# Will this change to a Trainium2 kernel pass its check?

The kernel runs 3 model parts in a row (olmo, olmoed, whisper) on the 8 cores of one Trainium2 chip. It is written with Tile and Bass and kept as a source tree under src/, which a build step joins into one file. The check builds it, runs it in the instruction-level simulator with the race detector on, and compares the outputs with a reference. The source before the change passes.

## The change

~~~diff
--- a/src/common/arena.py
+++ b/src/common/arena.py
@@ -35,18 +35,20 @@
     def __init__(self, arena, index, banks, stream, credits):
         self.arena, self.tc, self.nc, self.consts = arena, arena.tc, arena.nc, arena.consts
         self.index, self.banks, self.axis = index, dict(zip("UV", banks)), AXIS_X
-        self.stream, self.credits, self.line = stream, credits, arena.line
+        self.stream, self.credits = stream, credits
     def sb(self, name, shape, dtype=BF16):
         return self.arena.sb(f"{name}.{self.index}", shape, dtype)
     def bank(self, which, shape, dtype=F32):
         return self.arena.bank(self.banks[which], shape, dtype)
-    def close(self, i=0):
-        part = self.line.exchange.parts[i]
-        self.line.exchange.close(i)
-        for name, tile in part.items():
-            if name in self.credits:
-                probe = self.arena.sb("probe", [1, 1], F32)
-                self.stream.allow(self.credits[name], self.nc.gpsimd.tensor_copy(probe[:], first(tile)))
+    @property
+    def phase(self):
+        return self.arena.line.phase
+    def close(self, name):
+        tile = self.phase[name]
+        self.phase.close(name)
+        if name in self.credits:
+            probe = self.arena.sb("probe", [1, 1], F32)
+            self.stream.allow(self.credits[name], self.nc.gpsimd.tensor_copy(probe[:], first(tile)))
 def first(tile):
     ap = tile[:1]
     while len(ap.shape) > 2:
--- a/src/common/exchange.py
+++ b/src/common/exchange.py
@@ -2,31 +2,28 @@
 ROWS = "R p f -> S p R f"
 ON_ROWS = "R p f -> S (R p) f"
 SPREAD = "R t S c -> S t R c"
-class Exchange:
+class Phase:
     def __init__(self, tc, parts):
-        self.parts, self.incs, self.left = parts, [0] * len(parts), len(parts)
-        outs = [t[:] for part in parts for t in part.values()]
+        self.parts, self.incs, self.left = parts, dict.fromkeys(parts, 0), set(parts)
+        outs = [t[:] for tiles in parts.values() for t in tiles]
         self.context = tc.collective(replica_groups=GROUPS, shared_outs=outs, sems=len(parts))
         self.handle = self.context.__enter__()
+        self.sems = dict(zip(parts, self.handle.sems))
     def __getitem__(self, name):
-        return next(part[name] for part in self.parts if name in part)
-    def _send(self, name, out, mine, **pattern):
-        i = next(i for i, part in enumerate(self.parts) if name in part)
-        self.incs[i] += self.handle.remote_dma_broadcast_einops(out, mine, remote_sem=self.handle.sems[i], **pattern)
-    def gather(self, name, mine, pattern):
-        self._send(name, self[name][:], mine, repeat=pattern)
+        return self.parts[name][0]
+    def gather(self, name, mine, pattern, i=0):
+        self.incs[name] += self.handle.remote_dma_broadcast_einops(self.parts[name][i][:], mine, remote_sem=self.sems[name], repeat=pattern)
     def spread(self, name, mine, pattern, rows):
-        self._send(name, self[name][:rows], mine, rearrange=pattern)
-    def close(self, i=0):
-        self.handle.wait_inc(self.handle.sems[i], self.incs[i], acquire=[t[:] for t in self.parts[i].values()])
-        self.left -= 1
+        self.incs[name] += self.handle.remote_dma_broadcast_einops(self[name][:rows], mine, remote_sem=self.sems[name], rearrange=pattern)
+    def close(self, name):
+        self.handle.wait_inc(self.sems[name], self.incs[name], acquire=[t[:] for t in self.parts[name]])
+        self.left.remove(name)
         if not self.left:
             self.context.__exit__(None, None, None)
 class Line:
     def __init__(self, tc):
-        self.tc, self.exchange = tc, None
-    def expect(self, *parts):
-        assert self.exchange is None or not self.exchange.left, "the last exchange is still open"
-        self.exchange = Exchange(self.tc, parts)
-        return self.exchange
+        self.tc, self.phase = tc, None
+    def open(self, parts):
+        assert self.phase is None or not self.phase.left, f"still open: {self.phase.left}"
+        self.phase = Phase(self.tc, parts)
 
--- a/src/common/heads.py
+++ b/src/common/heads.py
@@ -15,6 +15,8 @@
     for k in range(16):
         nc.tensor.matmul(bank[:], hT[:, k, :], w[k], start=k == 0, stop=k == 15)
     w.done()
+def parts(lane, pages):
+    return [[lane.sb("ss_all", [CORES * 2 * len(pages), P], F32)]] + [[lane.arena.sb(p, [P, CORES, 2 * P])] for p in pages]
 class Heads:
     def __init__(self, lane, cfg, tables, kT, values):
         self.lane, self.cfg, self.tables, self.kT, self.values = lane, cfg, tables, kT, values
@@ -45,16 +47,15 @@
         nc.tensor.matmul(rows[:], self.ss[:], c.ident32[:], start=True, stop=True)
         mine = lane.sb("ss_rows", [2 * n, P], F32)
         nc.scalar.copy(mine[:], rows[:])
-        x = lane.line.exchange
-        x.gather("ss", mine[:], ON_ROWS)
-        lane.close()
+        x, ss = lane.phase, self.names[0]
+        x.gather(ss, mine[:], ON_ROWS)
+        lane.close(ss)
         qT = self.turn("qT", [self.rot[g][:, h, :] for g in range(n) for h in range(2)])
         self.qT = lane.sb("qT", [P, 2 * n, P])
         nc.vector.tensor_copy(self.qT[:], qT[:])
         yield 500, self.cfg.gap
         total = self.bank("row", [P, 2 * n])
-        nc.tensor.matmul(total[:], x["ss"][:], c.pick[2 * n][:], start=True, stop=True)
-        lane.line.expect(*({f"mix{g}": lane.arena.sb(p, [P, CORES, 2 * P])} for g, p in enumerate(self.mix_pages)))
+        nc.tensor.matmul(total[:], x[ss][:], c.pick[2 * n][:], start=True, stop=True)
         f, self.scales = lane.sb("factors", [P, 2 * n], F32), lane.sb("scales", [P, 2, n], F32)
         inverse_root(lane, f[:], total[:], 2048, self.cfg.eps)
         if self.r is not None:
@@ -108,10 +109,10 @@
         nc.scalar.activation(recip[:], sums[:], ACT.Ln)
         nc.scalar.activation(recip[:], recip[:], ACT.Exp, scale=-1.0)
         nc.vector.tensor_tensor(mixT[:], mix[:], recip[:], op=ALU.mult)
-        x = lane.line.exchange
-        x.gather(f"mix{g}", mixT[:].rearrange("p h t -> p (h t)"), ROWS)
-        lane.close(g)
-        return x[f"mix{g}"][:].rearrange("p r (h t) -> p (r h) t", h=2)
+        x, name = lane.phase, self.names[1 + g]
+        x.gather(name, mixT[:].rearrange("p h t -> p (h t)"), ROWS)
+        lane.close(name)
+        return x[name][:].rearrange("p r (h t) -> p (r h) t", h=2)
     def out_project(self, g, heads, wo):
         y = self.bank(f"y{g}", [P, 2, P])
         for m in range(2):
@@ -119,9 +120,8 @@
                 self.nc.tensor.matmul(y[:, m, :], wo[k][:, m * P : (m + 1) * P], heads[:, k, :], start=k == 0, stop=k == 15)
         wo.done()
         return y
-    def run(self, x, w, mix_pages, r=None, before=None):
-        self.mix_pages, n = mix_pages, 2 * self.n
-        self.lane.line.expect({"ss": self.lane.sb("ss_all", [CORES * n, P], F32)})
+    def run(self, x, w, names, r=None, before=None):
+        self.names = names
         yield from self.project(x, w, r, before)
         yield from self.norm_factors()
         yield from self.weigh()
--- a/src/common/layout.py
+++ b/src/common/layout.py
@@ -2,7 +2,7 @@
 SLOT_BYTES = 8192
 SLOTS = 16
 FIXED = [("ident", 256), ("mask", 256), ("ones", 256), ("ones32", 512), ("ident32", 512), ("scalars", 32), ("probe", 32), ("pick_2", 32), ("pick_4", 32)]
-FIXED += [("vec_1", 128), ("vec_2", 352), ("mem_kT", 4608), ("mem_v", 3840)]
+FIXED += [("vec_1", 128), ("vec_2", 352), ("mem_kT", 4608), ("mem_v", 3840), ("sums_x", 768)]
 FIXED += [(f"{k}_{i}", 1024) for i in range(3) for k in ("cos_table", "sin_table")]
 FIXED += [("kT_1", 1024), ("kT_2", 512)] + [(f"values_{i}", 512) for i in range(3)] + [("own", 1024), ("own_out", 512), ("gates", 32)]
 ROT = [("rot_0", 1024), ("rot_1", 1024), ("qT", 1024)]
@@ -28,23 +28,23 @@
 ]
 SMALL = [
     [("ss_all", 512), ("rows_0", 512), ("rows_1", 512), ("ss", 32), ("factors", 32), ("scales", 32), ("top", 32), ("r", 32), ("factor", 32)],
-    [("rows_0", 512), ("all_sums", 768), ("top", 32), ("merge_top", 96), ("merge_sum", 96), ("merge_w", 160), ("merge_s", 160), ("merge_r", 96)],
+    [("rows_0", 512), ("top", 32), ("merge_top", 96), ("merge_sum", 96), ("merge_w", 160), ("merge_s", 160), ("merge_r", 96)],
 ]
 GLU = [("clamped", 1024), ("sig", 1024), ("pre", 1024), ("hid", 512), ("hidT_0", 512), ("hidT_1", 512)]
 PAGES = [
-    ["x_nat_0", "mix_all_0", "rs_out_0", "mix_all_2", "rs_out_2", "nat_2", "rs_out_3"],
-    ["x_nat_1", "mix_all_1", "rs_out_1", "nat_0"],
-    ["y_all_0", "rs_in_0", "h_all_2"],
-    ["y_all_1", "rs_in_1", "nat_1"],
-    ["y2_all_0", "rs_in_2"],
-    ["y2_all_1", "out_all"],
+    ["x_nat_0", "mix_all_0", "rs_in_0", "rs_out_2", "nat_2", "rs_out_3"],
+    ["x_nat_1", "mix_all_1", "y2_all_0", "rs_in_2"],
+    ["y_all_0", "mix_all_2", "nat_0"],
+    ["y_all_1", "h_all_2"],
+    ["rs_in_1", "nat_1"],
+    ["y2_all_1"],
     [["xT_1"]],
     [],
-    ["hT_2", "x4T"],
+    ["rs_out_0", "hT_2", "rs_out_1", "x4T"],
 ]
 OVER_PAGES = {
-    1: [("mix_all_3", 4608), ("x_all_3", 3072), ("ln_t", 1920), ("ln_h", 1920), ("partials", 5440)],
-    6: [("bias_v", 640), ("q_self", 960), ("q_cross", 960), ("own_3", 768), ("rs_in_3", 4096)],
+    1: [("mix_all_3", 4608), ("x_all_c", 3072), ("x_all_m", 3072), ("partials", 5440), ("sums_c", 768), ("sums_m", 768)],
+    6: [("bias_v", 640), ("q_self", 960), ("q_cross", 960), ("own_3", 768), ("ln_t", 1920), ("ln_h", 1920)],
     8: [("cos_raw", 384), ("sin_raw", 384), ("gain_rows", 2048), ("vec_rows_1", 256), ("vec_rows_2", 256), ("bias_cv", 640)],
 }
 def build_plan():
--- a/src/common/norms.py
+++ b/src/common/norms.py
@@ -14,19 +14,20 @@
     row = lane.sb(f"row_{tile}", [1, P], F32)
     nc.scalar.copy(row[:], total[:])
     return row
-def own_part(lane, page, tile=0):
-    return {f"own{tile}": lane.arena.sb(page, [P, CORES, 2 * P]), f"rows{tile}": lane.sb(f"rows_{tile}", [CORES, P], F32)}
-def send_own(lane, own, squares, tile=0):
-    x = lane.line.exchange
-    x.gather(f"own{tile}", own[:].rearrange("p m t -> p (m t)"), ROWS)
-    x.gather(f"rows{tile}", square_row(lane, squares, tile)[:], ON_ROWS)
-    lane.close(tile)
-    return x[f"own{tile}"][:].rearrange("p r (m t) -> p (r m) t", m=2), x[f"rows{tile}"]
-def send_scaled(lane, y, gain, tile=0):
+def own_part(lane, page, row):
+    return [lane.arena.sb(page, [P, CORES, 2 * P]), lane.sb(f"rows_{row}", [CORES, P], F32)]
+def send_own(lane, name, own, squares, tile=0):
+    x = lane.phase
+    x.gather(name, own[:].rearrange("p m t -> p (m t)"), ROWS)
+    x.gather(name, square_row(lane, squares, tile)[:], ON_ROWS, 1)
+    lane.close(name)
+    every, rows = x.parts[name]
+    return every[:].rearrange("p r (m t) -> p (r m) t", m=2), rows
+def send_scaled(lane, name, y, gain, tile=0):
     yg = lane.sb(f"yg_{tile}", [P, 2, P])
     for m in range(2):
         lane.nc.vector.tensor_scalar(yg[:, m, :], y[:, m, :], gain[:, m : m + 1], None, op0=ALU.mult)
-    return send_own(lane, yg, y[:], tile)
+    return send_own(lane, name, yg, y[:], tile)
 def add_normed(lane, every, rows, eps, x):
     nc = lane.nc
     total = lane.bank("V", [P, P])
--- a/src/common/reduce.py
+++ b/src/common/reduce.py
@@ -1,14 +1,15 @@
 from src.common.consts import CORES, P
 from src.common.exchange import SPREAD
-def send_partials(lane, accs, mine, page, tokens=P):
-    nc = lane.nc
-    x = lane.line.expect({"partials": lane.arena.sb(page, [P, CORES, 256])})
+def partials_part(arena, page):
+    return [arena.sb(page, [P, CORES, 256])]
+def send_partials(lane, name, accs, mine, tokens=P):
+    nc, x = lane.nc, lane.phase
     flat = mine[:].rearrange("t s c -> t (s c)")
     for n, acc in enumerate(accs):
         (nc.vector.tensor_copy if n % 2 else nc.scalar.copy)(flat[:tokens, n * 512 : n * 512 + acc.shape[1]], acc[:tokens])
-    x.spread("partials", mine[:tokens], SPREAD, tokens)
-    lane.close()
-    return x["partials"]
+    x.spread(name, mine[:tokens], SPREAD, tokens)
+    lane.close(name)
+    return x[name]
 def sum_received(lane, every, tokens=P):
     y = lane.bank("U", [P, 2, tokens])
     for m in range(2):
--- a/src/olmo/config.py
+++ b/src/olmo/config.py
@@ -10,6 +10,6 @@
 GAP_FEED = 600
 GAP_SEND, GAP_SETTLE = 8500, 8500
 CREDIT = 16
-CREDITS = {"own0": 9}
-SETTLE_CREDITS = {"partials": 2, "own0": 4}
+CREDITS = {"y_0": 9}
+SETTLE_CREDITS = {"sum_0": 2, "y2_0": 4}
 
--- a/src/olmo/stages.py
+++ b/src/olmo/stages.py
@@ -1,9 +1,9 @@
 from src.common.consts import CORES, P
 from src.common.glu import glu
-from src.common.heads import Heads
+from src.common.heads import Heads, parts
 from src.common.norms import add_normed, own_part, send_scaled
 from src.common.order import chain
-from src.common.reduce import send_partials, sum_received
+from src.common.reduce import partials_part, send_partials, sum_received
 from src.common.transpose import to_channels, to_natural
 from src.olmo import config
 def load_x(arena, w, g):
@@ -16,16 +16,19 @@
         self.x = arena.sb("xT_1", [P, 16, 2 * P])
     def tile(self, g):
         return self.x[:, :, g * P : (g + 1) * P]
+    def parts(self):
+        lane = self.lane
+        heads = parts(lane, ("mix_all_0", "mix_all_1"))
+        return dict(zip(("ss", "mix_0", "mix_1"), heads)) | {f"y_{g}": own_part(lane, f"y_all_{g}", g) for g in range(2)}
     def attend(self, nats, w, tables, values, aside):
         arena, lane, gain = self.arena, self.lane, "olmo_g_a2"
         turn = lambda g: to_channels(arena, config.TURN_BANKS, nats[g], self.tile(g))
         yield from turn(0)
         heads = Heads(lane, config.HEADS, tables, arena.sb("kT_1", [P, 2, 2 * P]), values)
-        mixes = yield from heads.run(self.x, w, ("mix_all_0", "mix_all_1"), before=lambda g: g and chain(turn(1), aside))
-        lane.line.expect(own_part(lane, "y_all_0", 0), own_part(lane, "y_all_1", 1))
+        mixes = yield from heads.run(self.x, w, ("ss", "mix_0", "mix_1"), before=lambda g: g and chain(turn(1), aside))
         sent = []
         for g in range(2):
-            sent.append(send_scaled(lane, heads.out_project(g, mixes[g], w["o"]), self.vec[gain], g))
+            sent.append(send_scaled(lane, f"y_{g}", heads.out_project(g, mixes[g], w["o"]), self.vec[gain], g))
             yield 3500, config.GAP_OUT * g
         self.second = sent[1]
         add_normed(lane, *sent[0], config.EPS, self.tile(0))
@@ -39,13 +42,14 @@
     def feed(self, blocks, gap):
         self.accs = []
         yield from glu(self.arena, self.x, [lambda b=b: b for b in blocks], self.accs, gap=gap)
+    def parts(self, lane):
+        g = self.g
+        return {f"sum_{g}": partials_part(self.arena, f"rs_in_{g}"), f"y2_{g}": own_part(lane, f"y2_all_{g}", 0)}
     def send(self, lane):
-        self.received = send_partials(lane, self.accs, self.arena.sb(f"rs_out_{self.g}", [P, CORES, 256]), f"rs_in_{self.g}")
+        self.received = send_partials(lane, f"sum_{self.g}", self.accs, self.arena.sb(f"rs_out_{self.g}", [P, CORES, 256]))
         yield 0, config.GAP_SEND
     def settle(self, lane):
-        y = sum_received(lane, self.received)
-        lane.line.expect(own_part(lane, f"y2_all_{self.g}"))
-        sent = send_scaled(lane, y, self.vec["olmo_g_m2"])
+        sent = send_scaled(lane, f"y2_{self.g}", sum_received(lane, self.received), self.vec["olmo_g_m2"])
         yield 1800, config.GAP_SETTLE
         add_normed(lane, *sent, config.EPS, self.x)
         yield 300, 1000
--- a/src/olmoed/config.py
+++ b/src/olmoed/config.py
@@ -5,7 +5,7 @@
 LANE_BANKS = (6, 7)
 EXPERTS = 4
 GAP_SEND = 4000
-CREDITS = {"ss": 3, "mix0": 2, "own0": 26, "partials": 0}
+CREDITS = {"ss_2": 3, "mix_2": 2, "h": 26, "sum_2": 0}
 GAP = 300
 WAIT = 2700
 
--- a/src/olmoed/stages.py
+++ b/src/olmoed/stages.py
@@ -1,9 +1,9 @@
 import concourse.bass as bass
 from src.common.consts import ACT, ALU, CORES, F32, P
 from src.common.glu import glu
-from src.common.heads import Heads
+from src.common.heads import Heads, parts
 from src.common.norms import inverse_root, own_part, send_own
-from src.common.reduce import send_partials, sum_received
+from src.common.reduce import partials_part, send_partials, sum_received
 from src.olmoed import config, plan
 def scaled_input(arena, x, gain):
     h = arena.sb("hT_2", [P, 16, P])
@@ -33,19 +33,23 @@
         self.arena, self.lane, self.vec = arena, lane, vec
         self.weights = plan.attention_weights(stream, w)
         self.blocks = plan.expert_blocks(stream, w, config.EXPERTS)
+    def parts(self):
+        lane = self.lane
+        return dict(zip(("ss_2", "mix_2"), parts(lane, ("mix_all_2",)))) | {"h": own_part(lane, "h_all_2", 1)}
+    def late_parts(self):
+        return {"sum_2": partials_part(self.arena, "rs_in_2")}
     def attend(self, x, table, values, pid):
         arena, lane, nc, vec = self.arena, self.lane, self.lane.nc, self.vec
         h, kT = scaled_input(arena, x, vec["olmoed_g_a"]), arena.sb("kT_2", [P, 2, P])
         heads = Heads(lane, config.HEADS, [lambda: table], kT, values)
-        (mix,) = yield from heads.run(h, self.weights, ("mix_all_2",), input_factor(lane, x))
-        lane.line.expect(own_part(lane, "h_all_2"))
+        (mix,) = yield from heads.run(h, self.weights, ("ss_2", "mix_2"), input_factor(lane, x))
         y = heads.out_project(0, mix, self.weights["o"])
         self.own = own = arena.sb("own", [P, 2, P], F32)
         nc.vector.tensor_tensor(own[:], x[:, bass.ds(pid * 2, 2), :], y[:], op=ALU.add)
         h = lane.sb("yg_0", [P, 2, P])
         for m in range(2):
             nc.vector.tensor_scalar(h[:, m, :], own[:, m, :], vec["olmoed_g_m"][:, m : m + 1], None, op0=ALU.mult)
-        self.h, self.rows = send_own(lane, h, own[:])
+        self.h, self.rows = send_own(lane, "h", h, own[:])
         yield 3500, config.GAP_SEND
     def experts(self, gates):
         arena, lane = self.arena, self.lane
@@ -56,7 +60,7 @@
         yield from glu(arena, self.h, self.blocks, self.accs, r, lambda u: factor[:, u // 2 : u // 2 + 1], gap=config.GAP)
     def send(self):
         lane = self.lane
-        self.received = send_partials(lane, self.accs, self.arena.sb("rs_out_2", [P, CORES, 256]), "rs_in_2")
+        self.received = send_partials(lane, "sum_2", self.accs, self.arena.sb("rs_out_2", [P, CORES, 256]))
         yield 0, 3500
     def settle(self):
         y = sum_received(self.lane, self.received)
--- a/src/schedule.py
+++ b/src/schedule.py
@@ -52,17 +52,27 @@
             made.append(table(2))
             yield 300, 0
         first = olmo.Layer(arena, lane(0, olmo_config.LANE_BANKS, olmo_config.CREDITS), vec)
+        line = arena.line
+        line.open(first.parts())
         side = weave(first.attend(x_nat, weights, [lambda: table(0), lambda: table(1)], values[:2], aside()), memory.fill())
         a, b = (olmo.TokenTile(first, g) for g in range(2))
+        def open_next():
+            line.open(a.parts(lanes[0]) | block.parts() | b.parts(lanes[1]))
+            yield 300, 0
         lanes = [lane(i, olmo_config.SETTLE_BANKS, c) for i, c in enumerate((olmo_config.SETTLE_CREDITS, {}))]
-        finish(weave(a.feed(blocks, olmo_config.GAP_FEED), chain(first.attend_second(), side or ())))
+        lanes = [lane(i, olmo_config.SETTLE_BANKS, c) for i, c in enumerate((olmo_config.SETTLE_CREDITS, {}))]
+        feed = a.feed(blocks, olmo_config.GAP_FEED)
+        finish(weave(feed, chain(first.attend_second(), open_next(), side or ())))
         side = weave(chain(a.send(lanes[0]), a.settle(lanes[0])), b.feed(blocks, 0))
         finish(weave(block.attend(a.x, made[0], values[2:], pid), side))
         pause = lambda: iter([(olmoed_config.WAIT, 0)])
         stores = [olmo.store(arena, t, g, outs[0], (6, 7)) for g, t in enumerate((a, b))]
         last = whisper.Block(arena, lane(1, whisper_config.BANKS, whisper_config.CREDITS), stream, w3, vec3)
         last.load()
-        side = chain(b.send(lanes[1]), pause(), b.settle(lanes[1]), *stores)
+        def open_last():
+            line.open(block.late_parts() | last.first_parts())
+            yield 300, 0
+        side = chain(b.send(lanes[1]), pause(), b.settle(lanes[1]), open_last(), *stores)
         finish(weave(block.experts(gates), side))
         whisper_plan.add_vectors(vec3, w3, whisper_plan.own_columns(nc.sync))
         vec3.load(nc.sync)
@@ -73,6 +83,7 @@
         nat = arena.sb("nat_2", [P, 2048])
         warm = warmth(arena, 5, made[0][0][:].rearrange("p h a e -> p (h a e)"))
         weave(last.enter(mine), warm)
+        line.open(last.parts())
         side = chain(to_natural(arena, (4,), last.input, nat), warm)
         weave(last.attend(), side)
         nc.scalar.dma_start(out=outs[1], in_=nat[:])
--- a/src/whisper/block.py
+++ b/src/whisper/block.py
@@ -1,11 +1,11 @@
 from src.common.consts import F32, P
 from src.whisper import config as c
 from src.whisper import plan
-from src.whisper.cross import cross_attention, expect_partials, merge
-from src.whisper.ffn import feed, finish, split_own
-from src.whisper.norm import expect_own, layer_norm, send_own
+from src.whisper.cross import cross_attention, merge, merge_part
+from src.whisper.ffn import feed, finish, parts, split_own
+from src.whisper.norm import layer_norm, own_part, send_own
 from src.whisper.project import accumulate, add_own
-from src.whisper.selfattn import expect_heads, project_heads, self_attention
+from src.whisper.selfattn import heads_part, project_heads, self_attention
 class Block:
     def __init__(self, arena, lane, stream, w, vec):
         self.arena, self.lane, self.nc, self.stream, self.w = arena, lane, arena.nc, stream, w
@@ -15,6 +15,7 @@
         at = plan.own_columns(self.nc.sync)
         self.wt = {k: s.k_tiles(w[f"w_{k}"]) for k in ("q", "k", "v")}
         self.wt["o"] = plan.self_out(s, w["w_o"], at)
+        self.slot = s.scratch([P, 16, 256])
         self.wt["cq"] = s.k_tiles(w["w_cq"])
         self.wt["co"] = plan.cross_out(s, w["w_co"], at)
         self.wt |= {k: s.k_tiles(w[f"w_{k}"]) for k in ("up", "down")}
@@ -25,46 +26,46 @@
         nc.sync.dma_start(out=self.bias_v[:], in_=self.w["b_v"].partition_broadcast(P))
         for q in (self.q_self, self.q_cross):
             nc.gpsimd.memset(q[:], 0.0)
-    def send(self, x):
-        x, self.sums = send_own(self.lane, x)
+    def first_parts(self):
+        return {"x": own_part(self.lane, "x4T", P, "sums_x")}
+    def parts(self):
+        arena, out = self.arena, {"heads": heads_part(self.arena), "merge": merge_part(self.arena)}
+        return out | {k: own_part(self.lane, f"x_all_{k}", c.T, f"sums_{k}") for k in ("c", "m")} | parts(self.slot[0])
+    def send(self, name, x):
+        x, self.sums = send_own(self.lane, name, x)
         self.x = x[:, : c.KT, : c.T]
         return x
-    def send_own(self):
+    def send_own(self, name):
         x = self.lane.sb("x", [P, 2, c.T])
         self.nc.vector.tensor_copy(x[:], self.own[:])
-        self.send(x)
+        self.send(name, x)
     def enter(self, mine):
-        expect_own(self.lane, "x4T", P)
-        self.input = self.send(mine)
+        self.input = self.send("x", mine)
         self.own = self.arena.sb("own_3", [P, 2, c.T], F32)
         self.nc.vector.tensor_copy(self.own[:], mine[:, :, : c.T])
         yield 300, 3000
     def attend(self):
         lane, nc, v = self.lane, self.nc, self.vec
-        expect_heads(lane)
         h = layer_norm(lane, self.x, self.sums, v("g_a"), v("b_a"))
         yield 300, 2400
         heads = yield from self_attention(lane, h, self.wt, {"q": v("b_q"), "k": v("b_k")}, self.bias_v, self.q_self, (0, 1, 2, 3, 7))
         y = yield from project_heads(lane, heads, self.wt["o"])
-        expect_own(lane, "x_all_3", c.T)
         for k in ("q", "k", "v"):
             self.wt[k].done()
         add_own(nc, self.own, y, v("b_o"))
-        self.send_own()
+        self.send_own("c")
         yield 1500, 3000
     def cross(self, memory):
         lane, v = self.lane, self.vec
-        expect_partials(lane)
         h = layer_norm(lane, self.x, self.sums, v("g_c"), v("b_c"))
         yield 300, 2400
         partial = yield from cross_attention(lane, h, self.wt["cq"], v("b_cq"), self.q_cross, memory)
         mixed = yield from merge(lane, partial)
-        expect_own(lane, "x_all_3", c.T)
         y = lane.bank("U", [P, 2, c.T])
         accumulate(self.nc, y, [(self.wt["co"][k], mixed[:, k, :]) for k in range(c.KT)])
         self.wt["co"].done()
         add_own(self.nc, self.own, y, v("b_co"))
-        self.send_own()
+        self.send_own("m")
         yield 2000, 3000
     def feed(self, out):
         lane, v = self.lane, self.vec
--- a/src/whisper/config.py
+++ b/src/whisper/config.py
@@ -11,5 +11,5 @@
 BANKS = (6, 7)
 MEMORY_BANKS = (6, 7)
 PARTS = ((0, 128), (128, 128), (256, 64))
-CREDITS = {"sums": 4, "heads": 1, "partials": 1}
+CREDITS = {"x": 5, "heads": 1, "c": 4, "merge": 1}
 
--- a/src/whisper/cross.py
+++ b/src/whisper/cross.py
@@ -43,14 +43,14 @@
     nc.vector.tensor_copy(partial[:, :WORDS].bitcast(BF16).rearrange("t (h e) -> t h e", h=c.HEADS), out[:])
     yield 5000, 0
     return partial
-def expect_partials(lane):
-    lane.line.expect({"partials": lane.arena.sb("partials", [c.T, CORES, WORDS + 2 * c.HEADS], F32)})
+def merge_part(arena):
+    return [arena.sb("partials", [c.T, CORES, WORDS + 2 * c.HEADS], F32)]
 def merge(lane, partial):
     nc, T, arena, H = lane.nc, c.T, lane.arena, c.HEADS
-    x = lane.line.exchange
-    every = x["partials"]
-    x.gather("partials", partial[:], ROWS)
-    lane.close()
+    x = lane.phase
+    every = x["merge"]
+    x.gather("merge", partial[:], ROWS)
+    lane.close("merge")
     yield 0, 3000
     pairs = every[:].rearrange("t (g b) w -> t g b w", b=2)
     sums, low = pairs[:, :, :, WORDS : WORDS + H], pairs[:, :, :, WORDS + H :]
--- a/src/whisper/ffn.py
+++ b/src/whisper/ffn.py
@@ -3,6 +3,8 @@
 from src.common.reduce import send_partials
 from src.whisper import config as c
 HID = 5
+def parts(slot):
+    return {"sum_3": [slot[:, :CORES, :]], "out": [slot[: c.T, CORES:, :]]}
 def hidden(lane, h, w, bias):
     nc, out = lane.nc, lane.arena.bank(4, [P, HID, c.T])
     for f in range(HID):
@@ -23,7 +25,7 @@
         for n, a in enumerate(accs):
             nc.tensor.matmul(a[:], hid[:, f, :], w["down"][f][:, n * 512 : n * 512 + a.shape[1]], start=f == 0, stop=f == HID - 1)
     w["down"].done()
-    every = send_partials(lane, accs, mine, "rs_in_3", c.T)
+    every = send_partials(lane, "sum_3", accs, mine, c.T)
     yield 5000, 3500
     return every
 def split_own(lane, own, bias):
@@ -36,7 +38,7 @@
     return high, low
 def finish(lane, every, terms, out):
     nc, T, ident = lane.nc, c.T, lane.consts.ident
-    x = lane.line.expect({"out": lane.arena.sb("out_all", [T, CORES, 256])})
+    x = lane.phase
     y = lane.bank("U", [T, 256])
     for r in range(CORES):
         nc.tensor.matmul(y[:], ident[:T, :T], every[:T, r, :], start=r == 0, stop=False)
@@ -46,6 +48,6 @@
     nat = lane.sb("nat", [T, 256])
     nc.vector.tensor_copy(nat[:], y[:])
     x.gather("out", nat[:], ROWS)
-    lane.close()
+    lane.close("out")
     nc.sync.dma_start(out=out, in_=x["out"][:, : c.OWNERS, :].rearrange("t r c -> t (r c)"))
 
--- a/src/whisper/norm.py
+++ b/src/whisper/norm.py
@@ -1,11 +1,11 @@
 from src.common.consts import ACT, ALU, CORES, F32, P
 from src.common.exchange import ON_ROWS, ROWS
 from src.whisper import config as c
-def expect_own(lane, page, tokens):
-    lane.line.expect({"x": lane.arena.sb(page, [P, CORES, 2 * tokens]), "sums": lane.sb("all_sums", [CORES, 2 * c.T], F32)})
-def send_own(lane, x):
-    nc, T, exchange = lane.nc, c.T, lane.line.exchange
-    exchange.gather("x", x[:].rearrange("p m t -> p (m t)"), ROWS)
+def own_part(lane, page, tokens, sums):
+    return [lane.arena.sb(page, [P, CORES, 2 * tokens]), lane.arena.sb(sums, [CORES, 2 * c.T], F32)]
+def send_own(lane, name, x):
+    nc, T, phase = lane.nc, c.T, lane.phase
+    phase.gather(name, x[:].rearrange("p m t -> p (m t)"), ROWS)
     sq = lane.sb("squares", [P, 2, T], F32)
     nc.scalar.activation(sq[:], x[:, :, :T], ACT.Square)
     total = lane.bank("V", [1, 2, T])
@@ -14,9 +14,10 @@
             nc.tensor.matmul(total[:, i, :], ones[:, :1], src[:, m, :T], start=m == 0, stop=m == 1)
     sums = lane.sb("sums", [1, 2 * T], F32)
     nc.scalar.copy(sums[:], total[:].rearrange("o i t -> o (i t)"))
-    exchange.gather("sums", sums[:], ON_ROWS)
-    lane.close()
-    return exchange["x"][:].rearrange("p r (m t) -> p (r m) t", m=2), exchange["sums"]
+    phase.gather(name, sums[:], ON_ROWS, 1)
+    lane.close(name)
+    every, sums = phase.parts[name]
+    return every[:].rearrange("p r (m t) -> p (r m) t", m=2), sums
 def layer_norm(lane, x, sums, gain, bias):
     nc, T, half = lane.nc, c.T, c.KT // 2
     share = lane.sb("share", [c.OWNERS, P], F32)
--- a/src/whisper/selfattn.py
+++ b/src/whisper/selfattn.py
@@ -41,16 +41,16 @@
     for rows, which, n in ((slice(0, 64), slice(0, 5, 2), 3), (slice(64, 128), slice(1, 4, 2), 2)):
         nc.vector.tensor_tensor(heads[rows, :n, :], mix[rows, which, :], inverse[rows, which, :], op=ALU.mult)
     return heads
-def expect_heads(lane):
-    lane.line.expect({"heads": lane.arena.sb("mix_all_3", [P, CORES, 3 * c.T])})
+def heads_part(arena):
+    return [arena.sb("mix_all_3", [P, CORES, 3 * c.T])]
 def lane0(arena, name, shape, dtype=None):
     return arena.sb(f"{name}.0", shape, dtype) if dtype else arena.sb(f"{name}.0", shape)
 def project_heads(lane, heads, wo):
     T = c.T
-    x = lane.line.exchange
+    x = lane.phase
     every = x["heads"]
     x.gather("heads", heads[:].rearrange("p i t -> p (i t)"), ROWS)
-    lane.close()
+    lane.close("heads")
     yield 500, 3000
     steps = [(wo[0][:n, i, g], every[:n, 2 * g, i * T : (i + 1) * T]) for g in range(c.GROUPS) for i, (_, n) in enumerate(c.PARTS)]
     y = lane.bank("U", [P, 2, T])
~~~

## Review

The diff moves several shared tiles between pages, places sums_x, sums_c, sums_m, ln_t and ln_h anew, and opens whole phases early. Starting from the PAGES and OVER_PAGES hunk: how does build_plan give each name its offset, and which names share each page before the change?

~~~text
$ cat -n src/common/layout.py | sed -n '1,80p'
1	PAGE = 4096
2	SLOT_BYTES = 8192
3	SLOTS = 16
4	FIXED = [("ident", 256), ("mask", 256), ("ones", 256), ("ones32", 512), ("ident32", 512), ("scalars", 32), ("probe", 32), ("pick_2", 32), ("pick_4", 32)]
5	FIXED += [("vec_1", 128), ("vec_2", 352), ("mem_kT", 4608), ("mem_v", 3840)]
6	FIXED += [(f"{k}_{i}", 1024) for i in range(3) for k in ("cos_table", "sin_table")]
7	FIXED += [("kT_1", 1024), ("kT_2", 512)] + [(f"values_{i}", 512) for i in range(3)] + [("own", 1024), ("own_out", 512), ("gates", 32)]
8	ROT = [("rot_0", 1024), ("rot_1", 1024), ("qT", 1024)]
9	HEADS = [("pT_0", 512), ("pT_1", 1024), ("mixT_0", 512), ("mixT_1", 512)]
10	TILE = lambda g: [(f"{n}_{g}", 512) for n in ("yg", "sq", "row")]
11	NORM = [("log", 512), ("rbc", 256), ("part0", 1024), ("part1", 1024)]
12	LANES = [
13	    [
14	        ROT + [("rope_a", 1024), ("rope_b", 1024)],
15	        ROT + [("ss_rows", 512)],
16	        ROT + HEADS + [("probs_0", 512), ("probs_1", 1024)],
17	        ROT + HEADS + [("recip_0", 1024), ("recip_1", 1024)],
18	        TILE(0) + TILE(1) + NORM,
19	        [("sq_a", 1024), ("sq_b", 1024)],
20	        [("kT", 576), ("v", 640), ("shifted", 1920), ("weights", 960), ("weightsT", 960), ("inverse", 1920)],
21	        [("cross_0", 1536), ("cross_1", 1536), ("cross_2", 1536), ("crossT_0", 1152), ("crossT_1", 1152), ("partial", 704)],
22	    ],
23	    [
24	        TILE(0) + NORM,
25	        [("heads", 576), ("x", 384), ("squares", 768), ("sums", 768), ("share", 512), ("mean", 384), ("var", 384), ("inv", 384), ("hid_T", 960), ("high", 384), ("low", 384), ("nat", 512)],
26	        [("even", 2560), ("odd", 2560), ("mixed", 1920)],
27	    ],
28	]
29	SMALL = [
30	    [("ss_all", 512), ("rows_0", 512), ("rows_1", 512), ("ss", 32), ("factors", 32), ("scales", 32), ("top", 32), ("r", 32), ("factor", 32)],
31	    [("rows_0", 512), ("all_sums", 768), ("top", 32), ("merge_top", 96), ("merge_sum", 96), ("merge_w", 160), ("merge_s", 160), ("merge_r", 96)],
32	]
33	GLU = [("clamped", 1024), ("sig", 1024), ("pre", 1024), ("hid", 512), ("hidT_0", 512), ("hidT_1", 512)]
34	PAGES = [
35	    ["x_nat_0", "mix_all_0", "rs_out_0", "mix_all_2", "rs_out_2", "nat_2", "rs_out_3"],
36	    ["x_nat_1", "mix_all_1", "rs_out_1", "nat_0"],
37	    ["y_all_0", "rs_in_0", "h_all_2"],
38	    ["y_all_1", "rs_in_1", "nat_1"],
39	    ["y2_all_0", "rs_in_2"],
40	    ["y2_all_1", "out_all"],
41	    [["xT_1"]],
42	    [],
43	    ["hT_2", "x4T"],
44	]
45	OVER_PAGES = {
46	    1: [("mix_all_3", 4608), ("x_all_3", 3072), ("ln_t", 1920), ("ln_h", 1920), ("partials", 5440)],
47	    6: [("bias_v", 640), ("q_self", 960), ("q_cross", 960), ("own_3", 768), ("rs_in_3", 4096)],
48	    8: [("cos_raw", 384), ("sin_raw", 384), ("gain_rows", 2048), ("vec_rows_1", 256), ("vec_rows_2", 256), ("bias_cv", 640)],
49	}
50	def build_plan():
51	    plan = {}
52	    def put(entries, at, suffix=""):
53	        for name, size in entries:
54	            plan[name + suffix] = (at, size)
55	            at += -(-size // 32) * 32
56	        return at
57	    at = put(FIXED + GLU, 0)
58	    for lane, groups in enumerate(LANES):
59	        at = put(SMALL[lane], at, f".{lane}")
60	        at = max(put(group, at, f".{lane}") for group in groups)
61	    for i, names in enumerate(PAGES):
62	        end = put(OVER_PAGES.get(i, ()), at)
63	        assert end <= at + PAGE * (len(PAGES) - i)
64	        for name in names:
65	            put([(name, PAGE)] if isinstance(name, str) else [(name[0], 2 * PAGE)], at)
66	        at += PAGE
67	    return plan, at
~~~

The diff's schedule.py hunk opens a phase inside open_next and again in open_last, and defines lanes twice. In which order do the feeds, stores, late table loads and the openings stand on the schedule?

~~~text
$ cat -n src/schedule.py | sed -n '1,80p'
1	from src.common.arena import Arena, Lane
2	from src.common.consts import ENGINES, P
3	from src.common.order import chain, finish, warmth, weave
4	from src.common.rope import tables
5	from src.common.stream import Stream
6	from src.common.transpose import to_natural
7	from src.common.vectors import Vectors, load_all
8	from src.olmo import config as olmo_config
9	from src.olmo import plan as olmo_plan
10	from src.olmo import stages as olmo
11	from src.olmoed import config as olmoed_config
12	from src.olmoed import stages as olmoed
13	from src.whisper import block as whisper
14	from src.whisper import config as whisper_config
15	from src.whisper import memory as whisper_memory
16	from src.whisper import plan as whisper_plan
17	ORDERED = {ENGINES.PE, ENGINES.Activation, ENGINES.DVE, ENGINES.Pool, ENGINES.SP}
18	def load_rope(arena, w1, w2):
19	    raw = [arena.sb(n, [P, 3, 64]) for n in ("cos_raw", "sin_raw")]
20	    gains = arena.sb("gain_rows", [1, 2, 512])
21	    loads = []
22	    for i, (w, part) in enumerate(((w1, slice(0, 2)), (w2, slice(2, 3)))):
23	        loads += [(t[:, part, :], w[k].rearrange("(g p) e -> p g e", p=P)) for k, t in zip(("cos", "sin"), raw)]
24	        loads += [(gains[:, i, 256 * j : 256 * (j + 1)], w[k].unsqueeze(0)) for j, k in enumerate(("g_qn", "g_kn"))]
25	    load_all(arena.tc, arena.nc.scalar, loads, [*raw, gains], "rope")
26	    return lambda i: tables(arena, i, 5, gains[:, i // 2, :], *(t[:, i, :] for t in raw))
27	def run(tc, ins, outs):
28	    nc = tc.nc
29	    layers = {n: {k.removeprefix(n + "_"): v for k, v in ins.items() if k.startswith(n + "_")} for n in ("olmo", "olmoed", "whisper")}
30	    w1, w2, w3 = layers.values()
31	    with tc.manual_schedule(engines=ORDERED):
32	        arena = Arena(tc)
33	        stream, vec, vec3 = Stream(arena), Vectors(arena, 1), Vectors(arena, 2)
34	        pid = nc.vector.partition_id()
35	        x_nat = [olmo.load_x(arena, w1, 0)]
36	        table = load_rope(arena, w1, w2)
37	        lane = lambda i, banks, credits: Lane(arena, i, banks, stream, credits)
38	        weights = olmo_plan.attention_weights(stream, w1)
39	        memory = whisper_memory.Memory(arena, stream, w3, vec)
40	        blocks = olmo_plan.glu_blocks(stream, w1)
41	        block = olmoed.Block(arena, lane(0, olmoed_config.LANE_BANKS, olmoed_config.CREDITS), stream, w2, vec)
42	        stream.allow(3)
43	        x_nat.append(olmo.load_x(arena, w1, 1))
44	        for name, src in (("olmo_g_a2", w1["g_a2"]), ("olmo_g_m2", w1["g_m2"]), ("olmoed_g_a", w2["g_a"]), ("olmoed_g_m", w2["g_m"]), ("whisper_b_ck", w3["b_ck"])):
45	            vec.add(name, src)
46	        gates = arena.sb("gates", [P, olmoed_config.EXPERTS])
47	        vec.load(nc.sync, [(gates, w2["gates"]), (memory.bias, w3["b_cv"].partition_broadcast(P))])
48	        stream.allow(olmo_config.CREDIT - 3)
49	        values, made = [arena.sb(f"values_{i}", [P, 256]) for i in range(3)], []
50	        def aside():
51	            vec.flip(5)
52	            made.append(table(2))
53	            yield 300, 0
54	        first = olmo.Layer(arena, lane(0, olmo_config.LANE_BANKS, olmo_config.CREDITS), vec)
55	        side = weave(first.attend(x_nat, weights, [lambda: table(0), lambda: table(1)], values[:2], aside()), memory.fill())
56	        a, b = (olmo.TokenTile(first, g) for g in range(2))
57	        lanes = [lane(i, olmo_config.SETTLE_BANKS, c) for i, c in enumerate((olmo_config.SETTLE_CREDITS, {}))]
58	        finish(weave(a.feed(blocks, olmo_config.GAP_FEED), chain(first.attend_second(), side or ())))
59	        side = weave(chain(a.send(lanes[0]), a.settle(lanes[0])), b.feed(blocks, 0))
60	        finish(weave(block.attend(a.x, made[0], values[2:], pid), side))
61	        pause = lambda: iter([(olmoed_config.WAIT, 0)])
62	        stores = [olmo.store(arena, t, g, outs[0], (6, 7)) for g, t in enumerate((a, b))]
63	        last = whisper.Block(arena, lane(1, whisper_config.BANKS, whisper_config.CREDITS), stream, w3, vec3)
64	        last.load()
65	        side = chain(b.send(lanes[1]), pause(), b.settle(lanes[1]), *stores)
66	        finish(weave(block.experts(gates), side))
67	        whisper_plan.add_vectors(vec3, w3, whisper_plan.own_columns(nc.sync))
68	        vec3.load(nc.sync)
69	        last.prepare()
70	        finish(block.send())
71	        vec3.flip(0)
72	        mine = block.settle()
73	        nat = arena.sb("nat_2", [P, 2048])
74	        warm = warmth(arena, 5, made[0][0][:].rearrange("p h a e -> p (h a e)"))
75	        weave(last.enter(mine), warm)
76	        side = chain(to_natural(arena, (4,), last.input, nat), warm)
77	        weave(last.attend(), side)
78	        nc.scalar.dma_start(out=outs[1], in_=nat[:])
79	        weave(chain(last.cross(memory), last.feed(outs[2])), warm)
80	        arena.close()
~~~

The diff's parts functions place most tiles of a phase through arena.sb or lane.sb when the phase opens. How does Arena.sb place a tile by name, does a new request release the former tile, and how are lane names such as ss_all and rows resolved?

~~~text
$ cat -n src/common/arena.py | sed -n '1,75p'
1	from contextlib import ExitStack
2	from math import prod
3	import concourse.bass as bass
4	from src.common.consts import AXIS_X, BF16, F32, P, Consts
5	from src.common.exchange import Line
6	from src.common.layout import SLOT_BYTES, SLOTS, build_plan
7	BANK_BYTES = 2048
8	SIZES = {BF16: 2, F32: 4}
9	class Arena:
10	    def __init__(self, tc):
11	        self.tc, self.nc = tc, tc.nc
12	        self.plan, self.ring_at = build_plan()
13	        self.stack = ExitStack()
14	        self.sbuf = self.stack.enter_context(tc.tile_pool(name="sbuf", bufs=1))
15	        self.psum = self.stack.enter_context(tc.tile_pool(name="psum", bufs=1, space=bass.MemoryType.PSUM))
16	        self.made, self.line = 0, Line(tc)
17	        self.consts = Consts(self)
18	    def _tile(self, pool, name, shape, dtype, offset):
19	        self.made += 1
20	        name = f"{name.replace('.', '_l')}_{self.made}"
21	        return pool.tile(shape, dtype, name=name, tag=name, offset=offset)
22	    def sb(self, name, shape, dtype=BF16):
23	        at, size = self.plan[name]
24	        assert prod(shape[1:]) * SIZES[dtype] <= size, (name, shape)
25	        return self._tile(self.sbuf, name, shape, dtype, at)
26	    def slot(self, i):
27	        assert i < SLOTS
28	        return self._tile(self.sbuf, f"slot{i}", [P, SLOT_BYTES // 2], BF16, self.ring_at + i * SLOT_BYTES)
29	    def bank(self, n, shape, dtype=F32, banks=1):
30	        assert prod(shape[1:]) * SIZES[dtype] <= banks * BANK_BYTES, shape
31	        return self._tile(self.psum, f"bank{n}", shape, dtype, n * BANK_BYTES)
32	    def close(self):
33	        self.stack.close()
34	class Lane:
35	    def __init__(self, arena, index, banks, stream, credits):
36	        self.arena, self.tc, self.nc, self.consts = arena, arena.tc, arena.nc, arena.consts
37	        self.index, self.banks, self.axis = index, dict(zip("UV", banks)), AXIS_X
38	        self.stream, self.credits, self.line = stream, credits, arena.line
39	    def sb(self, name, shape, dtype=BF16):
40	        return self.arena.sb(f"{name}.{self.index}", shape, dtype)
41	    def bank(self, which, shape, dtype=F32):
42	        return self.arena.bank(self.banks[which], shape, dtype)
43	    def close(self, i=0):
44	        part = self.line.exchange.parts[i]
45	        self.line.exchange.close(i)
46	        for name, tile in part.items():
47	            if name in self.credits:
48	                probe = self.arena.sb("probe", [1, 1], F32)
49	                self.stream.allow(self.credits[name], self.nc.gpsimd.tensor_copy(probe[:], first(tile)))
50	def first(tile):
51	    ap = tile[:1]
52	    while len(ap.shape) > 2:
53	        ap = ap[:, 0]
54	    return ap[:, :1]
~~~

The layout lines 34-49 and schedule lines 65-75 answer placement: x4T lies on page 8 beside vec_rows_2, and open_last makes x4T before vec3.load at line 68 and vec3.flip at line 71. Hazards: x4T against vec_rows_2; rs_out_0 on page 8 against cos_raw and gain_rows; sums_m against y2_all_1; mix_all_2 against y_all_0. Following Vectors from schedule line 7: when is vec_rows_2 made, written and read?

~~~text
$ cat -n src/common/vectors.py | sed -n '1,60p'
1	from src.common.consts import BF16, F32, P
2	class Vectors:
3	    def __init__(self, arena, group):
4	        self.arena, self.group, self.at, self.next, self.pieces = arena, group, {}, 0, []
5	    def add(self, name, src):
6	        n, first = src.shape[0], self.next
7	        full = n // P
8	        if full:
9	            self.pieces.append((slice(first, first + full), P, src[: full * P].rearrange("(k p) -> k p", p=P)))
10	        if n % P:
11	            self.pieces.append((slice(first + full, first + full + 1), n % P, src[full * P :].rearrange("(k p) -> k p", k=1)))
12	        self.next += -(-n // P)
13	        self.at[name] = (first, self.next)
14	    def load(self, queue, also=()):
15	        self.rows = self.arena.sb(f"vec_rows_{self.group}", [P, P], BF16)
16	        self.arena.nc.gpsimd.memset(self.rows[:], 0.0)
17	        loads = [(self.rows[rows, :n], src) for rows, n, src in self.pieces] + [(t[:], src) for t, src in also]
18	        load_all(self.arena.tc, queue, loads, [self.rows, *(t for t, _ in also)], f"vectors_{self.group}")
19	    def flip(self, bank):
20	        nc, arena = self.arena.nc, self.arena
21	        t = arena.bank(bank, [P, P], BF16)
22	        nc.tensor.transpose(t[:], self.rows[:], arena.consts.ident[:])
23	        self.columns = arena.sb(f"vec_{self.group}", [P, self.next], F32)
24	        nc.vector.tensor_copy(self.columns[:], t[:, : self.next])
25	    def __getitem__(self, name):
26	        a, b = self.at[name]
27	        return self.columns[:, a:b]
28	def load_all(tc, queue, loads, tiles, name):
29	    sem = tc.alloc_semaphore(name)
30	    with tc.tile_critical(name=name, done={(sem, 16 * len(loads)): [t[:] for t in tiles]}):
31	        for dst, src in loads:
32	            queue.dma_start(out=dst, in_=src).then_inc(sem, 16)
~~~

The arena lines 18-25 show each sb call makes a fresh tile at a chosen offset of one pool, without an explicit release. Overlap safety thus rests on the library. Following pool.tile from arena line 21: which lines of docs tell what a tile made over another tile's bytes does to the older one?

~~~text
$ grep -rnE 'offset=|overlap|released|deadlock|shared_outs' docs
(library or docs, not printed)
~~~

The vectors lines 14-24 answer: vec_rows_2 is made in load at schedule line 68, memset on gpsimd, read by the tensor transpose at line 71. The docs result points to the Tile page 02-tile.md, lines 48-65, on tile offsets. What must the first write of an overlapping tile wait for, and when does an older tile count as dead?

~~~text
$ cat -n docs/trainium-docs/programming-models/02-tile.md | sed -n '44,72p'
(library or docs, not printed)
~~~

The docs result did not show how shared_outs are treated, so that part stays open. From the diff's tc.collective call in exchange.py: where does the library define the collective, its shared_outs and its acquire?

~~~text
$ grep -rnE 'shared_outs|acquire=' lib/concourse
(library or docs, not printed)
~~~

The Tile page lines 48-63 say a tile's first write waits for the last use of tiles written earlier on its bytes. The lib result listed users of shared_outs, not its definition. Which lines of the Tile pages describe when a collective's shared outputs count as written, and when they are in use?

~~~text
$ grep -rnE 'shared_outs|tc\.collective|wait_inc' docs/trainium-docs/programming-models
(library or docs, not printed)
~~~

From the diff's tc.collective call: where in the library are the collective context and its wait_inc defined, so that entry and exit can be read?

~~~text
$ grep -rnE 'def collective\(|class .*Collective|def wait_inc|shared_outs:|def remote_dma_broadcast_einops|_shared_outs' lib/concourse
(library or docs, not printed)
~~~

The grep result did not show entry behaviour but pointed to lib/concourse/tile.py line 2266 for collective and 2329 for a helper taking shared_outs. What does opening the context do to the shared outputs: is a write or a release scheduled at entry, so that later tiles on those bytes wait for the receive?

~~~text
$ cat -n lib/concourse/tile.py | sed -n '2283,2362p'
(library or docs, not printed)
~~~

Apart from the collective, the diff places the sum_3 and out tiles in a slot from stream.scratch in whisper/block.py load. Does scratch already exist in the source, and who else uses it?

~~~text
$ grep -rnE 'scratch|\.slot|def (done|allow|k_tiles|load|_)|vec_rows|\.flip\(|bias_cv|rs_out_|slot\(|def order|class ' src
src/olmoed/stages.py:31:class Block:
src/olmoed/stages.py:32:    def __init__(self, arena, lane, stream, w, vec):
src/olmoed/stages.py:59:        self.received = send_partials(lane, self.accs, self.arena.sb("rs_out_2", [P, CORES, 256]), "rs_in_2")
src/whisper/memory.py:6:class Memory:
src/whisper/memory.py:7:    def __init__(self, arena, stream, w, vec):
src/whisper/memory.py:11:        self.bias = arena.sb("bias_cv", [P, c.COLS])
src/whisper/memory.py:13:        self.parts = [stream.scratch([P, c.KT // 2, c.FRAMES]) for _ in range(2)]
src/whisper/block.py:9:class Block:
src/whisper/block.py:10:    def __init__(self, arena, lane, stream, w, vec):
src/whisper/block.py:13:    def load(self):
src/whisper/ffn.py:18:    mine = arena.sb("rs_out_3", [P, CORES, 256])
src/schedule.py:18:def load_rope(arena, w1, w2):
src/schedule.py:51:            vec.flip(5)
src/schedule.py:71:        vec3.flip(0)
src/common/arena.py:9:class Arena:
src/common/arena.py:10:    def __init__(self, tc):
src/common/arena.py:18:    def _tile(self, pool, name, shape, dtype, offset):
src/common/arena.py:26:    def slot(self, i):
src/common/arena.py:34:class Lane:
src/common/arena.py:35:    def __init__(self, arena, index, banks, stream, credits):
src/common/stream.py:6:class Weights:
src/common/stream.py:7:    def __init__(self, stream, uses):
src/common/stream.py:9:    def __getitem__(self, k):
src/common/stream.py:13:    def done(self):
src/common/stream.py:16:class Stream:
src/common/stream.py:17:    def __init__(self, arena):
src/common/stream.py:29:    def allow(self, count, behind=None):
src/common/stream.py:37:        return i, self.arena.slot(i)
src/common/stream.py:38:    def load(self, weights, pieces):
src/common/stream.py:48:    def scratch(self, shape):
src/common/stream.py:53:    def k_tiles(self, ws, cols=None, first=0, count=None, uses=1, width=None):
src/common/consts.py:12:class Consts:
src/common/consts.py:13:    def __init__(self, arena):
src/common/vectors.py:2:class Vectors:
src/common/vectors.py:3:    def __init__(self, arena, group):
src/common/vectors.py:14:    def load(self, queue, also=()):
src/common/vectors.py:15:        self.rows = self.arena.sb(f"vec_rows_{self.group}", [P, P], BF16)
src/common/vectors.py:25:    def __getitem__(self, name):
src/common/vectors.py:28:def load_all(tc, queue, loads, tiles, name):
src/common/layout.py:35:    ["x_nat_0", "mix_all_0", "rs_out_0", "mix_all_2", "rs_out_2", "nat_2", "rs_out_3"],
(63 lines in all)
~~~

The tile.py lines 2353-2355 say the first barrier step carries the shared APs, except on HBM pairs, where the second does; the grep showed stream.py scratch at line 48, its slot order unread. Deciding hazard now: x4T opened before the vec_rows_2 memset. How does the barrier step at entry treat the shared APs, as a write that later tiles must wait behind?

~~~text
$ cat -n lib/concourse/tile.py | sed -n '2363,2442p'
(library or docs, not printed)
~~~

The last lines did not settle how Tile books shared APs at entry; line 2429 only gathers them in shared_aps. Closed on read lines: the layout offsets of x4T and vec_rows_2. Open: slot order of stream.scratch, the semaphore ring, early opening over x_nat_0, sums_m against y2_all_1. Question: does the x4T order make a cycle?

## Verdict

1. The change opens x4T in open_last, inside the weave at schedule.py lines 65-66. Before, enter at line 75 made it, after vec3.load (68) and vec3.flip (71).
2. layout.py lines 43 and 48: x4T takes bytes 0-4095 of page 8. vec_rows_2 starts at 384+384+2048+256 = 3072 of that page, so they share bytes 3072-3327.
3. vectors.py lines 15-22: vec_rows_2 is created at load, memset on gpsimd, filled by DMA and read by the tensor transpose in flip. Before, this finished its use ahead of x4T.
4. Now x4T is a shared output of an open collective (tile.py 2345-2354, 2429), while its data are sent at line 75 and read by the stages woven from line 77 on. The Tile page, lines 48-63: a first write waits for the last use of earlier written tiles on its bytes. The memset therefore likely waits for x4T's last reader.
5. That reader stands behind flip's transpose in the manual order of PE, and the transpose needs the memset. This closes a cycle, likely "Deadlock detected!".
6. Open: whether the entry signal counts as the earlier use; if not, peers could write over vec_rows_2, a data race. mix_all_0 opened over x_nat_0, sums_m (page 5 by sizes) over y2_all_1, and the scratch slot were not worked through and weigh less.
7. The cycle weighs most.

Forecast: deadlock.

## The check

~~~text
tile_stack_olmo_olmoed_whisper.py: 30 modules, 1356 lines
E   concourse.bass_interp.DeadlockException: Deadlock detected!
E   Tile vec_rows_2_411_2426 (needed by I-2427, InstMemset from src/common/vectors.py:16) is waiting for a slot of tag 'vec_rows_2_411' (without tag= or offset=, a tile's tag is its name) of pool 'sbuf' (bufs=1); live tiles on the bytes of that tag's free slots: x4T_385_2241.
E   If tiles on the same bytes must be live at the same time, give one of them other bytes, for example with offset= or a larger ring window.
Core 0 deadlocked waiting for tile slot vec_rows_2_411_2426 (space=SB, bytes=32768, tag=Some("vec_rows_2_411_sbuf_97")) in I-2427
(cores stuck: [0]; every core's waits and its program are in check.log)
1 failed
~~~

## Finding the cause

The check answered that the x4T order makes a cycle: the memset of vec_rows_2 waits while x4T is live. A cure may give vec_rows_2 other bytes, such as page 5 behind sums_m. Following that page: which lines use y2_all, the late vectors and the memory bias, which shares page 8 with x4T?

~~~text
$ grep -rnE 'y2_all|vec3|\.bias\b|vec_rows|x4T|last\.input|out_all|sums_m|open_last' src
src/whisper/memory.py:11:        self.bias = arena.sb("bias_cv", [P, c.COLS])
src/whisper/memory.py:20:        bias_k, bias_v = self.vec["whisper_b_ck"], self.bias
src/whisper/block.py:30:        return {"x": own_part(self.lane, "x4T", P, "sums_x")}
src/schedule.py:33:        stream, vec, vec3 = Stream(arena), Vectors(arena, 1), Vectors(arena, 2)
src/schedule.py:47:        vec.load(nc.sync, [(gates, w2["gates"]), (memory.bias, w3["b_cv"].partition_broadcast(P))])
src/schedule.py:70:        last = whisper.Block(arena, lane(1, whisper_config.BANKS, whisper_config.CREDITS), stream, w3, vec3)
src/schedule.py:72:        def open_last():
src/schedule.py:75:        side = chain(b.send(lanes[1]), pause(), b.settle(lanes[1]), open_last(), *stores)
src/schedule.py:77:        whisper_plan.add_vectors(vec3, w3, whisper_plan.own_columns(nc.sync))
src/schedule.py:78:        vec3.load(nc.sync)
src/schedule.py:81:        vec3.flip(0)
src/schedule.py:87:        side = chain(to_natural(arena, (4,), last.input, nat), warm)
src/common/vectors.py:15:        self.rows = self.arena.sb(f"vec_rows_{self.group}", [P, P], BF16)
src/common/layout.py:36:    ["x_nat_1", "mix_all_1", "y2_all_0", "rs_in_2"],
src/common/layout.py:40:    ["y2_all_1"],
src/common/layout.py:43:    ["rs_out_0", "hT_2", "rs_out_1", "x4T"],
src/common/layout.py:46:    1: [("mix_all_3", 4608), ("x_all_c", 3072), ("x_all_m", 3072), ("partials", 5440), ("sums_c", 768), ("sums_m", 768)],
src/common/layout.py:48:    8: [("cos_raw", 384), ("sin_raw", 384), ("gain_rows", 2048), ("vec_rows_1", 256), ("vec_rows_2", 256), ("bias_cv", 640)],
src/olmo/stages.py:47:        return {f"sum_{g}": partials_part(self.arena, f"rs_in_{g}"), f"y2_{g}": own_part(lane, f"y2_all_{g}", 0)}
~~~

The message names x4T_385 as the live tile on the bytes of vec_rows_2_411. The log holds every core's waits and its program. Which other tiles or instructions are named in check.log as waiting, so that a second cycle would show?

~~~text
$ grep -rnE 'waiting|live tiles|Deadlock' check.log
2:Core 0, ins I-3573, InstRemoteWaitInc from src/common/vectors.py:30 deadlocked waiting for instruction I-2427, InstMemset from src/common/vectors.py:16 to complete in instruction I-3573
3:Core 0, ins I-3574, InstNoOp from src/common/vectors.py:30 deadlocked waiting for instruction I-3573, InstRemoteWaitInc from src/common/vectors.py:30 to start in instruction I-3574
4:Core 0, ins I-2429, BassTileCriticalSection from src/common/vectors.py:30 deadlocked waiting for instruction I-3573, InstRemoteWaitInc from src/common/vectors.py:30 to start in instruction I-2429
5:Core 0, ins I-2429, BassTileCriticalSection from src/common/vectors.py:30 deadlocked waiting for instruction I-3574, InstNoOp from src/common/vectors.py:30 to start in instruction I-2429
6:Core 0, ins I-2446, InstRemoteWaitInc from src/common/vectors.py:30 deadlocked waiting for instruction I-3573, InstRemoteWaitInc from src/common/vectors.py:30 to complete in instruction I-2446
7:Core 0, ins I-2446, InstRemoteWaitInc from src/common/vectors.py:30 deadlocked waiting for instruction I-2429, BassTileCriticalSection from src/common/vectors.py:30 to start in instruction I-2446
8:Core 0, ins I-3575, InstNoOp from src/common/vectors.py:30 deadlocked waiting for instruction I-2446, InstRemoteWaitInc from src/common/vectors.py:30 to start in instruction I-3575
9:Core 0, ins I-3575, InstNoOp from src/common/vectors.py:30 deadlocked waiting for instruction I-2429, BassTileCriticalSection from src/common/vectors.py:30 to start in instruction I-3575
10:Core 0, ins I-3576, InstRemoteWaitInc from src/common/vectors.py:30 deadlocked waiting for instruction I-2446, InstRemoteWaitInc from src/common/vectors.py:30 to complete in instruction I-3576
11:Core 0, ins I-3576, InstRemoteWaitInc from src/common/vectors.py:30 deadlocked waiting for instruction I-3574, InstNoOp from src/common/vectors.py:30 to start in instruction I-3576
12:Core 0, ins I-3576, InstRemoteWaitInc from src/common/vectors.py:30 deadlocked waiting for instruction I-3575, InstNoOp from src/common/vectors.py:30 to start in instruction I-3576
13:Core 0, ins I-2450, InstDMACopy from src/whisper/block.py:26 deadlocked waiting for instruction I-3576, InstRemoteWaitInc from src/common/vectors.py:30 to start in instruction I-2450
14:Core 0, ins I-2451, InstMemset from src/whisper/block.py:28 deadlocked waiting for instruction I-2427, InstMemset from src/common/vectors.py:16 to start in instruction I-2451
15:Core 0, ins I-2452, InstMemset from src/whisper/block.py:28 deadlocked waiting for instruction I-2451, InstMemset from src/whisper/block.py:28 to start in instruction I-2452
16:Core 0, ins I-2458, InstRemoteDMABroadcastHostgenTriggerAnt from src/common/exchange.py:17 deadlocked waiting for instruction I-2452, InstMemset from src/whisper/block.py:28 to start in instruction I-2458
[cut]
~~~

The sources answered: y2_all_1 is the one name listed for page 5 at layout.py line 40, and its last stage b.settle is traced before open_last at schedule.py line 75. The log lines printed here all stand behind the memset I-2427. Does the kernel pass with vec_rows_2 on page 5 behind sums_m?

The message names vec_rows_2_411, whose memset at vectors.py line 16 waits for the live tile x4T_385. Both lie on page 8: x4T on bytes 0-4095, vec_rows_2 on 3072-3327. The change opens the phase holding x4T in open_last (schedule.py lines 72-75), ahead of vec3.load at line 78; before, x4T was made in enter, after vec3.flip. The entry makes x4T live, and its last readers are traced after enter. In check.log the memset I-2427 blocks the memsets I-2451 and I-2452 of prepare, then the send I-2458 of block.send. The sum of what block.send sends feeds the x exchange, so x4T can never be read and freed. The line that set it off is open_last's line.open, with vec_rows_2 left on page 8.

~~~diff
--- a/src/common/layout.py
+++ b/src/common/layout.py
@@ -43,9 +43,9 @@
     ["rs_out_0", "hT_2", "rs_out_1", "x4T"],
 ]
 OVER_PAGES = {
-    1: [("mix_all_3", 4608), ("x_all_c", 3072), ("x_all_m", 3072), ("partials", 5440), ("sums_c", 768), ("sums_m", 768)],
+    1: [("mix_all_3", 4608), ("x_all_c", 3072), ("x_all_m", 3072), ("partials", 5440), ("sums_c", 768), ("sums_m", 768), ("vec_rows_2", 256)],
     6: [("bias_v", 640), ("q_self", 960), ("q_cross", 960), ("own_3", 768), ("ln_t", 1920), ("ln_h", 1920)],
-    8: [("cos_raw", 384), ("sin_raw", 384), ("gain_rows", 2048), ("vec_rows_1", 256), ("vec_rows_2", 256), ("bias_cv", 640)],
+    8: [("cos_raw", 384), ("sin_raw", 384), ("gain_rows", 2048), ("vec_rows_1", 256), ("bias_cv", 640)],
 }
 def build_plan():
     plan = {}
~~~

The build likely gets past the memset: vec_rows_2 starts at 4608+3072+3072+5440+768+768 = 17728 from page 1, inside page 5, where y2_all_1 had its last use in b.settle. x4T then shares no bytes with it, both early openings stay, and the check likely passes.

~~~text
tile_stack_olmo_olmoed_whisper.py: 30 modules, 1356 lines
Relative error of output 0 in the simulator: 5.906e-03
Relative error of output 1 in the simulator: 6.335e-03
Relative error of output 2 in the simulator: 7.388e-03
1 passed
~~~

The fix was run again with one part left out at a time (lines of the changed kernel):
- src/common/layout.py:46: needed; without it: E   KeyError: 'vec_rows_2'
- src/common/layout.py:48: needed; without it: E   concourse.bass_interp.DeadlockException: Deadlock detected!

## Why

In the changed kernel, open_last in src/schedule.py opens the phase holding x4T before vec3.load creates vec_rows_2. src/common/layout.py puts x4T on bytes 0-4095 of page 8 and vec_rows_2 on bytes 3072-3327. Tile's scheduler stopped the build: the memset at src/common/vectors.py:16 waited for vec_rows_2's slot while x4T was live. check.log shows the memsets of prepare, then a send at exchange.py:17, waiting behind it. The x exchange, traced later in enter, sends what block.settle returns. Moving vec_rows_2 to page 5 gave a pass with open_last kept; leaving out its removal from page 8 brought the deadlock back.

In these runs, x4T and vec_rows_2 failed when they shared bytes and x4T's exchange opened before vec_rows_2's memset, and held when that exchange opened after vec3.flip or when they had separate bytes.

Read before the verdict: src/common/layout.py:1-80, src/schedule.py:1-80, src/common/arena.py:1-75, src/common/vectors.py:1-60, docs/trainium-docs/programming-models/02-tile.md:44-72, lib/concourse/tile.py:2283-2362, lib/concourse/tile.py:2363-2442.
